# Will this change to a Trainium2 kernel pass its check?

The kernel runs 3 model parts in a row (bertb, ebf, cerebras) on the 8 cores of one Trainium2 chip. It is written with Tile and Bass and kept as a source tree under src/, which a build step joins into one file. The check builds it, runs it in the instruction-level simulator with the race detector on, and compares the outputs with a reference. The source before the change passes.

## The change

~~~diff
--- a/src/common/stream.py
+++ b/src/common/stream.py
@@ -8,6 +8,7 @@
     halves: list
     done: int
     third: tuple = ()
+    offset: int = 0
 def by_chunks(source, k):
     rows = slice(None)
     return [((rows, slice(0, k)), source[:, 0:k]), ((rows, slice(k, None)), source[:, k:])]
@@ -19,11 +20,15 @@
     after: int
     third: tuple
 def place(arena, units):
-    out = {}
+    out, ring = {}, []
     for u, unit in enumerate(units):
         assert len(unit.halves) == 2, unit.name
-        t = arena.place(unit.name, unit.shape, BF16, BASE + u % N_SLOT * SLOT)
-        out[unit.name] = Placed(unit.name, t, u, unit.halves, units[u - N_SLOT].done if u >= N_SLOT else 0, unit.third)
+        after = 0
+        if not unit.offset:
+            after = ring[-N_SLOT].done if len(ring) >= N_SLOT else 0
+            ring.append(unit)
+        offset = unit.offset or BASE + (len(ring) - 1) % N_SLOT * SLOT
+        out[unit.name] = Placed(unit.name, arena.place(unit.name, unit.shape, BF16, offset), u, unit.halves, after, unit.third)
     return out
 def load(nc, s, units):
     for p in units:
--- a/src/ebf/attend.py
+++ b/src/ebf/attend.py
@@ -68,7 +68,7 @@
     tables.load(k, tables.LOG_EXP)
     k.nc.scalar.wait_ge(k.s.pool, n.pool)
     exponential(k, n, 0)
-def emit(k, n):
+def emit(k, n, diagonals):
     nc, s, att, t = k.nc, k.s, k.s.att, k.t
     for h in range(HEADS):
         if h + 1 < HEADS:
@@ -78,11 +78,11 @@
         if h == 0:
             nc.tensor.wait_ge(s.dve, n.dve - 9)
         elif h == 1:
-            conv.taps(k, n.pe, n.dve, 0, 7)
+            conv.taps(k, n.pe, n.dve, diagonals[0], 0, 7)
         elif h == 3:
-            conv.taps(k, n.pe + 2, n.dve + 1, 1, 7)
+            conv.taps(k, n.pe + 2, n.dve + 1, diagonals[1], 1, 7)
         elif h == 5:
-            conv.taps(k, n.pe + 3, n.dve + 2, 2, 7)
+            conv.taps(k, n.pe + 3, n.dve + 2, diagonals[2], 2, 7)
         elif h == 7:
             conv.project(k, n.pe + 4, n.dve + 3, 0, 7)
         turn(k, n, h)
--- a/src/ebf/conv.py
+++ b/src/ebf/conv.py
@@ -3,9 +3,10 @@
 from src.common.types import ALU
 from src.common.vec import column
 from src.ebf.config import MID, NEAR, TAPS
-def taps(k, pe, dve, g, bank):
+def taps(k, pe, dve, pool, g, bank):
     nc, s, t = k.nc, k.s, k.t
     nc.tensor.wait_ge(s.dve, dve)
+    nc.tensor.wait_ge(s.pool, pool)
     for c in range(4 * g, 4 * g + 4):
         u = t["uT"][:, c, :].rearrange("p (g q) -> p g q", g=3)
         op = accumulate(nc, k.arena.bank(bank, 128, MID, MID * (c % 4)), [(t["dg7"][:, c, j, :], u[:, :, j : j + NEAR]) for j in range(TAPS)])
--- a/src/ebf/merge.py
+++ b/src/ebf/merge.py
@@ -44,6 +44,7 @@
     nc, s, t = k.nc, k.s, k.t
     nc.tensor.wait_ge(s.dve, n.dve)
     nc.tensor.wait_ge(s.act, n.act)
+    nc.tensor.wait_ge(s.pool, n.pool)
     for b in range(2):
         ps = pair(k.arena, 4, 128)[:, b]
         part = slice(384 * b, 384 * b + 384)
@@ -61,7 +62,6 @@
         else:
             nc.vector.wait_ge(s.pe, n.pe + g + 1)
             nc.vector.tensor_copy(out, k.arena.bank(g, 128, 4 * OWN).rearrange("p (c q) -> p c q", c=4)).then_inc(s.dve, 1)
-    nc.tensor.wait_ge(s.pool, n.pool)
     tables.load(k, tables.SILU)
     for i in range(2):
         stream.arrived(nc.tensor, s, k.u[f"ebf_merge{i}"])
--- a/src/ebf/plan.py
+++ b/src/ebf/plan.py
@@ -68,11 +68,11 @@
         window = lambda q: bass.AP(pbpad, pid * -32 + (736 - 256 * (2 - q) + 6 * b * PB), [[1, 40], [PB, 6], [1, D]])
         parts = [(slice(40 * q, 40 * q + 40), window(q)) for q in range(3)]
         return Unit(f"ebf_bias{b}", [LOC, 6, D], parts[0:2], PE_ATTEND + 2 + 4 * b, parts[2])
-    part = lambda b, done: Unit(f"ebf_in{b}", [128, 6, D], by_chunks(w("in", D * b, D * b + D), 3), PE_GATE + done)
+    part = lambda b, done, offset=0: Unit(f"ebf_in{b}", [128, 6, D], by_chunks(w("in", D * b, D * b + D), 3), PE_GATE + done, (), offset)
     out = [
-        Unit("ebf_k", [128, 6, D], by_chunks(w("k", 0, D), 3), PE_KEYS + 7),
-        Unit("ebf_v", [128, 6, D], by_chunks(w("v", 0, D), 3), PE_GATE),
-        part(2, 6), part(3, 12), bias(0), part(0, 19), part(1, 26),
+        Unit("ebf_k", [128, 6, D], by_chunks(w("k", 0, D), 3), PE_KEYS + 7, (), A.DIAG),
+        Unit("ebf_v", [128, 6, D], by_chunks(w("v", 0, D), 3), PE_GATE, (), A.DIAG + A.SLOT),
+        part(2, 6, A.DIAG + 2 * A.SLOT), part(3, 12), bias(0), part(0, 19), part(1, 26),
         Unit("ebf_q", [128, 6, D], by_chunks(w("q", 0, D), 3), PE_SCALE),
         bias(1),
     ]
--- a/src/ebf/taps.py
+++ b/src/ebf/taps.py
@@ -1,17 +1,22 @@
 from src.common.types import ALU
 from src.common.vec import column
 from src.ebf.config import LOC, OWN, own
-def gate(k, n):
+from src.ebf.plan import PE_GATE
+def gate(k, n, lo, hi):
+    k.nc.gpsimd.wait_ge(k.s.pe, PE_GATE + 6)
+    k.nc.gpsimd.wait_ge(k.s.pool, n.pool)
+    diagonals(k, "dg7", column("ebf_taps"), 7, lo, hi)
+    return n._replace(pool=n.pool + hi - lo)
+def merge(k, n):
+    mid = k.t["vec"][:, column("ebf_merge_taps") + 12 : column("ebf_merge_taps") + 24]
+    k.nc.gpsimd.tensor_scalar(mid, mid, 1.0, None, ALU.add).then_inc(k.s.pool, 1)
+    k.nc.gpsimd.wait_ge(k.s.pool, n.pool + 1)
+    diagonals(k, "dg3", column("ebf_merge_taps"), 3, 0, 12)
+    return n._replace(pool=n.pool + 13)
+def query_bias(k, n):
     b_q = k.t["vec"][:, column("ebf_b_q") : column("ebf_b_q") + 6]
     k.nc.vector.tensor_scalar(b_q, b_q, 0.125, None, ALU.mult).then_inc(k.s.dve, 1)
-    diagonals(k, "dg7", column("ebf_taps"), 7)
-    return n._replace(dve=n.dve + 13)
-def merge(k, n):
-    mid = k.t["vec"][:, column("ebf_merge_taps") + 12 : column("ebf_merge_taps") + 24]
-    k.nc.vector.tensor_scalar(mid, mid, 1.0, None, ALU.add).then_inc(k.s.dve, 1)
-    k.nc.vector.wait_ge(k.s.dve, n.dve + 1)
-    diagonals(k, "dg3", column("ebf_merge_taps"), 3)
-    return n._replace(dve=n.dve + 13)
+    return n._replace(dve=n.dve + 1)
 def select(k, n):
     k.nc.gpsimd.memset(k.t["ones_f"][:], 1.0).then_inc(k.s.pool, 1)
     for name, first in (("sel", OWN), ("ha_own", OWN), ("qT", LOC)):
@@ -29,10 +34,10 @@
     for name in ("mT", "hid1T"):
         k.nc.gpsimd.memset(k.t[name][:, :, OWN:], 0.0).then_inc(k.s.pool, 1)
     return n._replace(pool=n.pool + 2)
-def diagonals(k, out, first, taps):
+def diagonals(k, out, first, taps, lo, hi):
     t, shape = k.t, [128, taps, 128]
-    for c in range(12):
+    for c in range(lo, hi):
         tap = t["vec"][:, first + c : first + c + 12 * (taps - 1) + 1 : 12]
         eye = t["ident"][:].unsqueeze(1).broadcast_to(shape)
-        k.nc.vector.tensor_tensor(t[out][:, c], eye, tap.unsqueeze(2).broadcast_to(shape), ALU.mult).then_inc(k.s.dve, 1)
+        k.nc.gpsimd.tensor_tensor(t[out][:, c], eye, tap.unsqueeze(2).broadcast_to(shape), ALU.mult).then_inc(k.s.pool, 1)
 
--- a/src/schedule.py
+++ b/src/schedule.py
@@ -78,8 +78,7 @@
     n = norms.norm_a(k, n)
     exchange.grant(k, "kv_free", pe=projected)
     normed = n.dve
-    n = taps.gate(k, n)
-    n = taps.merge(k, n)
+    n = taps.query_bias(k, n)
     before_up = n
     ffn.up(k, n, normed)
     n = ffn.down(k, before_up)
@@ -91,8 +90,9 @@
     ebf_project.send(k, n)
     n = taps.prob_rows(k, n)
     n = norms.norm_m0(k, n, bertb_plan.PE_END)
-    output.send(k, n)
     exchange.grant(k, "hand_free", dve=n.dve)
+    n = taps.gate(k, n, 0, 4)
+    first = n.pool
     n = gate.up(k, n)
     n = ebf_project.queries(k, n)
     queries = n
@@ -100,7 +100,11 @@
     ebf_attend.begin(k, queries._replace(pe=n.pe))
     n = gate.gains(k, n)
     n = taps.late_pads(k, n)
-    n = ebf_attend.emit(k, n)
+    rest = n.pool
+    n = taps.gate(k, n, 4, 12)
+    n = taps.merge(k, n)
+    n = ebf_attend.emit(k, n, (first, rest + 4, rest + 8))
+    output.send(k, n)
     n = cer_load.zero(k, n)
     cer_load.rows(k, n, pid)
     stream.load(k.nc, k.s, [u for u in k.u.values() if u.after > ebf_plan.PE_ATTEND])
~~~

## Review

The diff moves the diagonal tables from the vector engine to gpsimd, moves output.send behind ebf_attend.emit, and places three ebf units at A.DIAG. This read starts from the hunks in src/schedule.py. In which order do the stages stand around taps.gate, output.send and emit, and which counts does each hand on?

~~~text
$ cat -n src/schedule.py | sed -n '52,131p'
52	    nc, s, t = k.nc, k.s, k.t
53	    n = consts.emit(nc, s, Counts(), k.arena, t)
54	    early = [u for u in k.u.values() if not u.after]
55	    stream.load(nc, s, early[:6])
56	    load.rows_sync(k)
57	    load.own_sync(k, pid)
58	    stream.load(nc, s, early[6:])
59	    vec.load(nc, s, k.ins, t["vec_rows"])
60	    cer_load.columns(k, pid)
61	    ebf_load.position_bias(k)
62	    n = project.frames(k, n)
63	    n = project.emit(k, n)
64	    n = project.half_of_b(k, n)
65	    n = attend_order.emit(k, n)
66	    n = ffn.pads(k, n)
67	    n = mix.send_segs(k, n)
68	    n = mix.send_rest(k, n)
69	    padded = n.pool
70	    n = ffn.zero_rows(k, n)
71	    load.late_sync(k)
72	    ebf_load.rows(k, n.pool)
73	    ffn.residual(k)
74	    n = vec.transpose(nc, s, n, k.arena, t["vec_rows"], t["ident"], t["vec"], 4)
75	    n = ffn.project(k, n, padded)
76	    stream.load(nc, s, [u for u in k.u.values() if 0 < u.after <= ebf_plan.PE_ATTEND])
77	    projected = n.pe
78	    n = norms.norm_a(k, n)
79	    exchange.grant(k, "kv_free", pe=projected)
80	    normed = n.dve
81	    n = taps.gate(k, n)
82	    n = taps.merge(k, n)
83	    before_up = n
84	    ffn.up(k, n, normed)
85	    n = ffn.down(k, before_up)
86	    n = norms.norm_m1(k, n, bertb_plan.PE_DOWN + 1)
87	    return taps.select(k, n)
88	def ebf(k, n, pid):
89	    n = norm_in.emit(k, n)
90	    n = ebf_project.keys_values(k, n)
91	    ebf_project.send(k, n)
92	    n = taps.prob_rows(k, n)
93	    n = norms.norm_m0(k, n, bertb_plan.PE_END)
94	    output.send(k, n)
95	    exchange.grant(k, "hand_free", dve=n.dve)
96	    n = gate.up(k, n)
97	    n = ebf_project.queries(k, n)
98	    queries = n
99	    n = gate.scale(k, n)
100	    ebf_attend.begin(k, queries._replace(pe=n.pe))
101	    n = gate.gains(k, n)
102	    n = taps.late_pads(k, n)
103	    n = ebf_attend.emit(k, n)
104	    n = cer_load.zero(k, n)
105	    cer_load.rows(k, n, pid)
106	    stream.load(k.nc, k.s, [u for u in k.u.values() if u.after > ebf_plan.PE_ATTEND])
107	    n = merge.project(k, n)
108	    n = merge.emit(k, n)
109	    n = fold.bias_column(k, n)
110	    column = n.dve
111	    n = mlp.norm_m(k, n)
112	    normed = n.dve
113	    n = fold.keys_queries(k, n, column, 3)
114	    n = mlp.turn(k, n, normed)
115	    before_up = n
116	    mlp.up(k, n, n.dve)
117	    n = fold.weights(k, n, "kq", ebf_plan.PE_NORM_M + 1)
118	    n = mlp.down(k, before_up._replace(dve=n.dve))
119	    n = hand.norm_rows(k, n)
120	    normed = n.dve
121	    n = fold.values(k, n, 1)
122	    n = hand.send(k, n, normed)
123	    n = fold.weights(k, n, "v", ebf_plan.PE_HAND + 1)
124	    exchange.grant(k, "cer_free", dve=n.dve)
125	    ebf_output.send(k, n)
126	    exchange.collect(k, "out0", output.SENDS, k.s.done[0], k.dram["y0"])
127	    exchange.close(k, n, k.s.done[0])
128	    return n
129	def cerebras(k, n, pid):
130	    n = cer_load.masks(k, n)
131	    cer_load.residual(k, pid)
~~~

The order is printed: taps.gate for 0 to 4 follows norm_m0, the rest follows late_pads, and line 54 collects units whose after is zero. With an offset, place now gives after zero. From the plan hunk in the diff: which counts, tiles and units does src/ebf/plan.py set, and what is A.DIAG beside the tile placements?

~~~text
$ cat -n src/ebf/plan.py | sed -n '1,80p'
1	from concourse import bass
2	from src.bertb import plan as before
3	from src.common import arena as A
4	from src.common.stream import Unit, by_chunks
5	from src.common.types import BF16, F32
6	from src.ebf.config import D, LOC, MID, OWN
7	PE_NORM = before.PE_END
8	PE_KEYS = PE_NORM + 2
9	PE_GATE = PE_KEYS + 8
10	PE_QUERIES = PE_GATE + 26
11	PE_SCALE = PE_QUERIES + 6
12	PE_ATTEND = PE_SCALE + 1
13	PE_PROJECT = PE_ATTEND + 6
14	PE_MERGE = PE_PROJECT + 9
15	PE_NORM_M = PE_MERGE + 4
16	PE_UP = PE_NORM_M + 3
17	PE_DOWN = PE_UP + 12
18	PE_HAND = PE_DOWN + 1
19	PE_END = PE_HAND + 2
20	B_V, B_MERGE, B_DOWN = 0, 768, 1536
21	PB = 1552
22	def tensors(arena):
23	    diagonals = A.table(arena, A.DIAG, A.WORK, [("dg7", [128, 12, 7, 128], BF16, 0), ("dg3", [128, 12, 3, 128], BF16, 21504)])
24	    return diagonals | A.table(
25	        arena, A.WORK, A.END,
26	        [
27	            ("rows1", [128, 2304], BF16, 0),
28	            ("mixn", [128, D], BF16, 4608),
29	            ("mixT1", [128, 6, LOC], BF16, 6144),
30	            ("aT", [128, 12, LOC], BF16, 9632),
31	            ("uT", [128, 12, LOC], BF16, 12512),
32	            ("cT", [128, 12, LOC], BF16, 15392),
33	            ("sq", [128, 12, LOC], BF16, 18272),
34	            ("mean_g", [128, LOC], F32, 21152),
35	            ("var_g", [LOC, 2], F32, 21632),
36	            ("diag_g", [LOC, LOC], F32, 27840),
37	            ("gated", [128, 12, MID], BF16, 22112),
38	            ("pairT", [128, 12, MID], BF16, 24576),
39	            ("mT", [128, 12, 128], BF16, 15392),
40	            ("ones_f", [128, 128], F32, 74592),
41	            ("prob", [128, 2, D], BF16, 29344),
42	            ("probT", [128, 2, 6, 128], BF16, 32416),
43	            ("key_all", [128, 8, 6, OWN], BF16, 35648),
44	            ("value_all", [128, 6, D], BF16, 44864),
45	            ("xhat", [LOC, D], BF16, 54080),
46	            ("haT", [128, 6, LOC], BF16, 55616),
47	            ("hgT", [128, 6, LOC], BF16, 57056),
48	            ("key_own", [128, 6, OWN], BF16, 58496),
49	            ("value_own", [OWN, D], BF16, 59648),
50	            ("qT", [128, 6, 128], BF16, 61184),
51	            ("x2", [OWN, D], BF16, 65792),
52	            ("xhat2", [OWN, D], BF16, 67328),
53	            ("h2T", [128, 6, OWN], BF16, 68864),
54	            ("hid1T", [128, 12, 128], BF16, 18464),
55	            ("y1", [OWN, D], BF16, 61184),
56	            ("hand_all", [128, 8, 6, 32], BF16, 62720),
57	            ("max_sum", [LOC, 24], F32, 28320),
58	            ("sel", [LOC, 128], BF16, 74336),
59	            ("ha_own", [128, 6, 128], BF16, 68672),
60	            ("xhat3", [32, D], BF16, 54080),
61	            ("hand_own", [128, 6, 32], BF16, 58496),
62	        ],
63	    )
64	def units(ins, pbpad, pid):
65	    w = lambda name, c0, c1: ins[f"ebf_w_{name}"][:, c0:c1].rearrange("(k p) n -> p k n", p=128)
66	    rows = lambda name, r0, r1: ins[f"ebf_w_{name}"][r0:r1, :].rearrange("(k p) n -> p k n", p=128)
67	    def bias(b):
68	        window = lambda q: bass.AP(pbpad, pid * -32 + (736 - 256 * (2 - q) + 6 * b * PB), [[1, 40], [PB, 6], [1, D]])
69	        parts = [(slice(40 * q, 40 * q + 40), window(q)) for q in range(3)]
70	        return Unit(f"ebf_bias{b}", [LOC, 6, D], parts[0:2], PE_ATTEND + 2 + 4 * b, parts[2])
71	    part = lambda b, done: Unit(f"ebf_in{b}", [128, 6, D], by_chunks(w("in", D * b, D * b + D), 3), PE_GATE + done)
72	    out = [
73	        Unit("ebf_k", [128, 6, D], by_chunks(w("k", 0, D), 3), PE_KEYS + 7),
74	        Unit("ebf_v", [128, 6, D], by_chunks(w("v", 0, D), 3), PE_GATE),
75	        part(2, 6), part(3, 12), bias(0), part(0, 19), part(1, 26),
76	        Unit("ebf_q", [128, 6, D], by_chunks(w("q", 0, D), 3), PE_SCALE),
77	        bias(1),
78	    ]
79	    for b in range(2):
80	        out.append(Unit(f"ebf_out{b}", [128, 6, D], by_chunks(rows("out", D * b, D * b + D), 3), PE_PROJECT + 3))
~~~

In src/ebf/plan.py line 23 the tables dg7 and dg3 fill the range from A.DIAG to A.WORK: dg7 holds 12 x 7 x 128 x 2 = 21504 bytes, dg3 9216 behind it. The three moved units therefore share bytes with both tables. From A.DIAG and the stream hunk: who else is placed at DIAG, SLOT, BASE or WORK, and who passes after or calls stream.load or place?

~~~text
$ grep -rnE '\bDIAG\b|\bSLOT\b|N_SLOT|\bBASE\b|A\.WORK|^WORK|A\.END|stream\.(load|place|arrived)|\bearly\b|\.after\b|def (place|load|arrived|table)\b|dg7|dg3' src
src/ebf/mlp.py:35:            stream.arrived(nc.tensor, s, w)
src/ebf/mlp.py:51:            stream.arrived(nc.tensor, s, w)
src/ebf/project.py:16:    stream.arrived(nc.tensor, s, k.u["ebf_k"])
src/ebf/project.py:42:        stream.arrived(nc.tensor, s, w)
src/ebf/project.py:72:    stream.arrived(nc.tensor, s, w)
src/ebf/merge.py:23:    stream.arrived(nc.tensor, s, w)
src/ebf/merge.py:55:            op = accumulate(nc, k.arena.bank(g, 128, OWN, OWN * (c % 4)), [(t["dg3"][:, c, j, :], x[:, :, j : j + 32]) for j in range(3)])
src/ebf/merge.py:67:        stream.arrived(nc.tensor, s, k.u[f"ebf_merge{i}"])
src/ebf/gate.py:19:            stream.arrived(nc.tensor, s, w)
src/ebf/plan.py:23:    diagonals = A.table(arena, A.DIAG, A.WORK, [("dg7", [128, 12, 7, 128], BF16, 0), ("dg3", [128, 12, 3, 128], BF16, 21504)])
src/ebf/plan.py:25:        arena, A.WORK, A.END,
src/ebf/conv.py:11:        op = accumulate(nc, k.arena.bank(bank, 128, MID, MID * (c % 4)), [(t["dg7"][:, c, j, :], u[:, :, j : j + NEAR]) for j in range(TAPS)])
src/ebf/conv.py:23:        stream.arrived(nc.tensor, s, k.u[f"ebf_out{b}"])
src/ebf/taps.py:7:    diagonals(k, "dg7", column("ebf_taps"), 7)
src/ebf/taps.py:13:    diagonals(k, "dg3", column("ebf_merge_taps"), 3)
src/ebf/attend.py:13:        stream.arrived(nc.tensor, s, bias)
src/schedule.py:27:        early, late = t | cer_plan.early(arena), cer_plan.tensors(arena)
src/schedule.py:28:        t = early | late
src/schedule.py:33:        first = [x[:] for x in early.values()] + [arena.psum[:]] + [dram[x][:] for x in ("y1", "y1_all", "xpad", "pbpad")]
src/schedule.py:37:            k.u.update(stream.place(arena, bertb_plan.units(ins) + ebf_plan.units(ins, dram["pbpad"], pid) + cer_plan.units(ins, pid)))
src/schedule.py:54:    early = [u for u in k.u.values() if not u.after]
src/schedule.py:55:    stream.load(nc, s, early[:6])
src/schedule.py:58:    stream.load(nc, s, early[6:])
src/schedule.py:76:    stream.load(nc, s, [u for u in k.u.values() if 0 < u.after <= ebf_plan.PE_ATTEND])
src/schedule.py:106:    stream.load(k.nc, k.s, [u for u in k.u.values() if u.after > ebf_plan.PE_ATTEND])
src/common/arena.py:2:BASE = 16512
src/common/arena.py:3:SLOT = 9216
src/common/arena.py:4:N_SLOT = 11
src/common/arena.py:5:CONST = BASE + N_SLOT * SLOT
src/common/arena.py:7:DIAG = CONST + CONST_BYTES
src/common/arena.py:9:WORK = DIAG + DIAG_BYTES
src/common/arena.py:15:        stack.enter_context(nc.sbuf_tensor("slab", [128, END - BASE], U8))
src/common/arena.py:18:    def place(self, name, shape, dtype, offset):
src/common/arena.py:19:        assert BASE <= offset and offset % 32 == 0, (name, offset)
src/common/arena.py:25:def table(arena, base, limit, rows):
src/common/stream.py:2:from src.common.arena import BASE, N_SLOT, SLOT
src/common/stream.py:21:def place(arena, units):
src/common/stream.py:25:        t = arena.place(unit.name, unit.shape, BF16, BASE + u % N_SLOT * SLOT)
src/common/stream.py:26:        out[unit.name] = Placed(unit.name, t, u, unit.halves, units[u - N_SLOT].done if u >= N_SLOT else 0, unit.third)
src/common/stream.py:28:def load(nc, s, units):
(61 lines in all)
~~~

The grep lists stream.load only at lines 55, 58, 76 and 106 of src/schedule.py, and N_SLOT = 11 slots; plan.py, conv.py and merge.py are the files naming dg7 or dg3 outside taps.py. From the stream hunk: which engine and semaphore does load use for each unit, how does it wait on after, and does arrived rely on u or on the order of the loads?

~~~text
$ cat -n src/common/stream.py | sed -n '1,60p'
1	from typing import NamedTuple
2	from src.common.arena import BASE, N_SLOT, SLOT
3	from src.common.sems import N_LOAD
4	from src.common.types import BF16
5	class Unit(NamedTuple):
6	    name: str
7	    shape: list
8	    halves: list
9	    done: int
10	    third: tuple = ()
11	def by_chunks(source, k):
12	    rows = slice(None)
13	    return [((rows, slice(0, k)), source[:, 0:k]), ((rows, slice(k, None)), source[:, k:])]
14	class Placed(NamedTuple):
15	    name: str
16	    tensor: object
17	    number: int
18	    halves: list
19	    after: int
20	    third: tuple
21	def place(arena, units):
22	    out = {}
23	    for u, unit in enumerate(units):
24	        assert len(unit.halves) == 2, unit.name
25	        t = arena.place(unit.name, unit.shape, BF16, BASE + u % N_SLOT * SLOT)
26	        out[unit.name] = Placed(unit.name, t, u, unit.halves, units[u - N_SLOT].done if u >= N_SLOT else 0, unit.third)
27	    return out
28	def load(nc, s, units):
29	    for p in units:
30	        if p.after:
31	            nc.sync.wait_ge(s.pe, p.after)
32	        if p.number >= N_LOAD:
33	            nc.sync.wait_ge(s.load[p.number % N_LOAD], 32 * (p.number // N_LOAD))
34	        for index, source in p.halves:
35	            nc.sync.dma_start(out=p.tensor[index], in_=source).then_inc(s.load[p.number % N_LOAD], 16)
36	        if p.third:
37	            nc.sync.dma_start(out=p.tensor[p.third[0]], in_=p.third[1]).then_inc(s.first[p.name], 16)
38	def arrived(engine, s, p):
39	    engine.wait_ge(s.load[p.number % N_LOAD], 32 * (p.number // N_LOAD + 1))
40	    if p.third:
41	        engine.wait_ge(s.first[p.name], 16)
~~~

The DIAG range begins at CONST + CONST_BYTES in src/common/arena.py. From output.send, moved in the diff, and pool, on which the taps now count: where are units built and what are their done values, which lines increment or wait on s.pool, and what does gpsimd carry?

~~~text
$ grep -rnE 'gpsimd|s\.pool|pool=|\bUnit\(' src
src/ebf/output.py:4:    k.nc.gpsimd.wait_ge(k.s.dve, n.dve)
src/ebf/output.py:5:    k.nc.gpsimd.wait_ge(k.s.act, n.act)
src/ebf/norm_in.py:21:    return n._replace(dve=n.dve + 10, pool=n.pool + 2, act=n.act + 6, pe=n.pe + 2)
src/ebf/hand.py:7:    nc.gpsimd.wait_ge(s.tx, 112)
src/ebf/hand.py:8:    nc.gpsimd.wait_ge(s.dve, n.dve)
src/ebf/hand.py:9:    nc.gpsimd.wait_ge(s.act, n.act)
src/ebf/hand.py:15:    return n._replace(dve=n.dve + 4, pool=n.pool + 2)
src/ebf/hand.py:26:    nc.gpsimd.wait_ge(s.dve, n.dve + 1)
src/ebf/mlp.py:15:    return n._replace(dve=n.dve + 4, pool=n.pool + 2, act=n.act + 1)
src/ebf/project.py:45:        nc.tensor.wait_ge(s.pool, n.pool)
src/ebf/project.py:58:    nc.gpsimd.wait_ge(s.tx, 48)
src/ebf/project.py:61:        nc.gpsimd.wait_ge(s.dve, n.dve - 2 + 2 * i)
src/ebf/project.py:62:        nc.gpsimd.wait_ge(s.act, n.act - 3 + 2 * i)
src/ebf/project.py:66:        nc.gpsimd.wait_ge(s.act if i else s.dve, n.act if i else n.dve - 1)
src/ebf/merge.py:64:    nc.tensor.wait_ge(s.pool, n.pool)
src/ebf/gate.py:28:    return n._replace(pe=n.pe + 26, act=n.act + 24, dve=n.dve + 5, pool=n.pool + 1)
src/ebf/gate.py:51:    nc.gpsimd.wait_ge(s.dve, n.dve + 4)
src/ebf/gate.py:52:    nc.gpsimd.tensor_tensor(t["var_g"][:, 1:2], t["var_g"][:, 0:1], t["par"][0:LOC, 4:5], ALU.pow).then_inc(s.pool, 1)
src/ebf/gate.py:53:    nc.vector.wait_ge(s.pool, n.pool + 1)
src/ebf/plan.py:70:        return Unit(f"ebf_bias{b}", [LOC, 6, D], parts[0:2], PE_ATTEND + 2 + 4 * b, parts[2])
src/ebf/plan.py:71:    part = lambda b, done: Unit(f"ebf_in{b}", [128, 6, D], by_chunks(w("in", D * b, D * b + D), 3), PE_GATE + done)
src/ebf/plan.py:73:        Unit("ebf_k", [128, 6, D], by_chunks(w("k", 0, D), 3), PE_KEYS + 7),
src/ebf/plan.py:74:        Unit("ebf_v", [128, 6, D], by_chunks(w("v", 0, D), 3), PE_GATE),
src/ebf/plan.py:76:        Unit("ebf_q", [128, 6, D], by_chunks(w("q", 0, D), 3), PE_SCALE),
src/ebf/plan.py:80:        out.append(Unit(f"ebf_out{b}", [128, 6, D], by_chunks(rows("out", D * b, D * b + D), 3), PE_PROJECT + 3))
src/ebf/plan.py:81:    out.append(Unit("ebf_o", [128, 6, D], by_chunks(w("o", 0, D), 3), PE_MERGE))
src/ebf/plan.py:83:        out.append(Unit(f"ebf_merge{b}", [128, 6, D], by_chunks(rows("merge", D * b, D * b + D), 3), PE_NORM_M))
src/ebf/plan.py:85:        out.append(Unit(f"ebf_up{b}", [128, 6, D], by_chunks(w("mup", D * b, D * b + D), 3), PE_UP + 6 * b + 6))
src/ebf/plan.py:87:        out.append(Unit(f"ebf_down{b}", [128, 6, D], by_chunks(rows("mdown", D * b, D * b + D), 3), PE_HAND))
src/ebf/taps.py:16:    k.nc.gpsimd.memset(k.t["ones_f"][:], 1.0).then_inc(k.s.pool, 1)
src/ebf/taps.py:18:        k.nc.gpsimd.memset(k.t[name][..., first:], 0.0).then_inc(k.s.pool, 1)
src/ebf/taps.py:19:    k.nc.gpsimd.wait_ge(k.s.pool, n.pool + 4)
src/ebf/taps.py:20:    k.nc.gpsimd.tensor_copy(k.t["sel"][:, 0:OWN].rearrange("p (g q) -> p g q", g=3), own(k.t["ident"][0:LOC, 0:LOC])).then_inc(k.s.pool, 1)
src/ebf/taps.py:21:    return n._replace(pool=n.pool + 5)
src/ebf/taps.py:23:    k.nc.gpsimd.wait_ge(k.s.pool, n.pool)
src/ebf/taps.py:24:    k.nc.gpsimd.memset(k.t["prob"][96:128], 0.0).then_inc(k.s.pool, 1)
src/ebf/taps.py:25:    k.nc.gpsimd.wait_ge(k.s.pool, n.pool + 1)
src/ebf/taps.py:26:    return n._replace(pool=n.pool + 1)
src/ebf/taps.py:28:    k.nc.gpsimd.wait_ge(k.s.dve, n.dve)
src/ebf/taps.py:30:        k.nc.gpsimd.memset(k.t[name][:, :, OWN:], 0.0).then_inc(k.s.pool, 1)
(148 lines in all)
~~~

In src/common/stream.py, semaphore and wait follow p.number modulo N_LOAD: a unit numbered N_LOAD or more waits on the same semaphore for the unit N_LOAD numbers before it, so units of one remainder have to be loaded in the order of their numbers. The grep was cut at 40 of 148 lines. From bertb_plan.units in line 37 of src/schedule.py: how many units precede ebf_k, with which done values, and which tiles does that plan place below WORK?

~~~text
$ cat -n src/bertb/plan.py | sed -n '1,80p'
1	from concourse import bass
2	from src.bertb.config import D, HALF, LOC, T, WIDE
3	from src.common import arena as A
4	from src.common.stream import Unit, by_chunks
5	from src.common.types import BF16, F32
6	PAD = T + 8
7	def tensors(arena):
8	    first = [
9	        ("xs", [128, 10, D], BF16, 0),
10	        ("xT", [128, 6, PAD], BF16, 15360),
11	        ("wkqv", [128, 3, 6, 192], BF16, 30816),
12	        ("ka", [128, T], BF16, 42336),
13	        ("kb", [128, T], BF16, 44896),
14	        ("qa", [128, T], BF16, 47456),
15	        ("qbn", [64, PAD], BF16, 50016),
16	        ("qb", [128, 8 * HALF], BF16, 52608),
17	        ("vab", [128, 10, 2, 128], BF16, 54080),
18	        ("recv", [128, 8, WIDE], BF16, 59200),
19	        ("rows0", [128, 2112], BF16, 62272),
20	        ("own", [120, 2, D], BF16, 67136),
21	        ("gm_bm", [120, 2, D], BF16, 70208),
22	        ("pm", [128, 12], F32, 73280),
23	        ("nm", [128, 16], BF16, 73344),
24	        ("y0a", [128, 384], BF16, 73568),
25	        ("y0b", [120, D], BF16, 75104),
26	    ]
27	    over_xs = [
28	        ("pt", [128, 4, 512], BF16, 0),
29	        ("mixa", [64, PAD], BF16, 4096),
30	        ("send", [128, 8, LOC], BF16, 6688),
31	        ("rinv", [64, 512], F32, 9632),
32	        ("kept", [64, 2, 480], F32, 11680),
33	    ]
34	    ffn = [
35	        ("zhat0", [128, 384], BF16, 15392),
36	        ("zhat1", [120, D], BF16, 16896),
37	        ("x1T", [128, 6, WIDE], BF16, 18432),
38	        ("hidT", [128, 24, WIDE], BF16, 20736),
39	        ("tmp0", [128, 384], F32, 15392),
40	        ("gm_bm0", [128, 2, 384], BF16, 33024),
41	        ("tmp1", [120, D], F32, 29952),
42	    ]
43	    return A.table(arena, A.WORK, A.END, first + over_xs + ffn)
44	PE_PROJECT, PE_ATTEND, PE_VEC, PE_OUT, PE_NORM, PE_UP, PE_DOWN, PE_END = 1, 17, 20, 23, 25, 29, 53, 58
45	ATT = {"sc": 48, "mx": 48, "nm": 16, "rw": 16, "rc": 5, "st": 50, "ex": 50, "av": 50, "mv": 5}
46	B_KQV, B_O, B_DOWN = 0, 576, 1344
47	def units(ins):
48	    wo, up, down = ins["bertb_w_o"], ins["bertb_w_up"], ins["bertb_w_down"]
49	    lo, hi = slice(0, 64), slice(64, 128)
50	    out = []
51	    for h in range(2):
52	        a = bass.AP(wo, 128 * h * D, [[D, 64], [192 * D, 4], [1, D]])
53	        b = bass.AP(wo, 64 * D, [[D, 64], [192 * D, 4], [1, D]])
54	        out.append(Unit(f"bertb_wo{h}", [128, 4, D], [(lo, a), (hi, b)], PE_NORM))
55	    for b in range(4):
56	        src = up[:, 768 * b : 768 * b + 768].rearrange("(k p) n -> p k n", p=128)
57	        out.append(Unit(f"bertb_up{b}", [128, 6, 768], by_chunks(src, 3), PE_UP + 6 * b + 6))
58	    for b in range(4):
59	        src = down[768 * b : 768 * b + 768, :].rearrange("(k p) n -> p k n", p=128)
60	        out.append(Unit(f"bertb_down{b}", [128, 6, D], by_chunks(src, 3), PE_DOWN + b + 2))
61	    return out
~~~

The semaphore of a load is chosen with N_LOAD from src/common/sems.py, and the first grep was cut at 40 of 61 lines, before the bertb and cerebras files could be seen. From N_LOAD and A.DIAG: what is N_LOAD, how large are CONST_BYTES and DIAG_BYTES, and which further lines place tables by base?

~~~text
$ grep -rnE 'N_LOAD *=|_BYTES|A\.table\(|A\.[A-Z]+|^[A-Z]+ = .*|arena\.place\(|^    def (send|up)|^def send' src/common
src/common/norm.py:3:REGION = 16
src/common/arena.py:2:BASE = 16512
src/common/arena.py:3:SLOT = 9216
src/common/arena.py:5:CONST = BASE + N_SLOT * SLOT
src/common/arena.py:6:CONST_BYTES = 4096
src/common/arena.py:7:DIAG = CONST + CONST_BYTES
src/common/arena.py:8:DIAG_BYTES = 30720
src/common/arena.py:9:WORK = DIAG + DIAG_BYTES
src/common/arena.py:10:END = 229344
src/common/arena.py:11:BANK = 512
src/common/arena.py:32:        out[name] = arena.place(name, shape, dtype, base + offset)
src/common/stream.py:25:        t = arena.place(unit.name, unit.shape, BF16, BASE + u % N_SLOT * SLOT)
src/common/tables.py:2:GELU = "gelu_apprx_tanh_and_others"
src/common/tables.py:3:SILU = "silu_and_others"
src/common/consts.py:5:    return A.table(
src/common/consts.py:6:        arena, A.CONST, A.DIAG,
src/common/exchange.py:3:ARRIVED = 16
src/common/sems.py:2:N_LOAD = 8
src/common/sems.py:16:ATT = ("sc", "mx", "nm", "rw", "rc", "st", "ex", "av", "mv")
src/common/sems.py:17:RX = ("mix0a", "mix0b", "mix0c", "key0", "key1", "val0", "val1", "hand", "seg2", "mix2a", "mix2b", "row2a", "row2b", "sum2a", "sum2b", "out0", "out1", "out2a", "out2b", "kv_free", "hand_free", "cer_free")
src/common/sems.py:18:FIRST = ("pid", "wk", "wq", "wv", "x0", "x1", "x2", "x3", "x4", "vec", "row", "rows0", "xpad", "own", "bcast", "bcast0", "pbpad", "row1", "row2", "vec2", "xs2", "ebf_bias0", "ebf_bias1")
src/common/types.py:7:ALU = mybir.AluOpType
src/common/types.py:8:ACT = mybir.ActivationFunctionType
src/common/types.py:9:AX = mybir.AxisListType
src/common/vec.py:2:COLUMNS = [
~~~

The bertb plan holds 10 units, so ebf_k, ebf_v and ebf_in2 are numbers 10 to 12 and ebf_in3 takes ring slot 10; N_LOAD is 8, bytes at WORK start behind DIAG. Gate.up counts one pool increment (src/ebf/gate.py line 28 in the grep). From PE_GATE + 6 in taps.gate: who makes that increment, and does PE wait on it before its sixth count?

~~~text
$ cat -n src/ebf/gate.py | sed -n '1,66p'
1	from src.common import hidden, stream
2	from src.common.mm import accumulate, cols
3	from src.common.types import ACT, ALU
4	from src.common.vec import column
5	from src.ebf.config import CH, EPS, LOC
6	ORDER = tuple(range(12, 24)) + tuple(range(12))
7	SUM_AT, VAR_AT = 13, 20
8	def up(k, n):
9	    nc, s, t = k.nc, k.s, k.t
10	    bias = cols(t["vec"], column("ebf_b_in"), 24)
11	    for i, h in enumerate(ORDER):
12	        if i == SUM_AT:
13	            sum_channels(k, n)
14	            center(k, n)
15	        if i == VAR_AT:
16	            variance(k, n)
17	        w = k.u[f"ebf_in{h // 6}"]
18	        if h % 6 == 0:
19	            stream.arrived(nc.tensor, s, w)
20	        if i < 4:
21	            nc.tensor.wait_ge(s.dve, n.dve - 6)
22	            nc.tensor.wait_ge(s.act, n.act)
23	        ps, free = k.arena.bank(i % 4, 128, LOC), (s.act, n.act + i - 3) if i >= 4 else None
24	        weights = lambda c: w.tensor[:, c, 128 * (h % 6) : 128 * (h % 6) + 128]
25	        dst = t["uT"][:, h - 12, :] if h >= 12 else t["aT"][:, h, :]
26	        pairs, pe = [(weights(c), t["hgT"][:, c, :]) for c in range(6)], n.pe + i + 1 + (i >= SUM_AT) + (i >= VAR_AT)
27	        hidden.chunk(k, ps, pairs, free, pe, dst, ACT.Gelu_apprx_tanh, bias[h])
28	    return n._replace(pe=n.pe + 26, act=n.act + 24, dve=n.dve + 5, pool=n.pool + 1)
29	def sum_channels(k, n):
30	    k.nc.tensor.wait_ge(k.s.act, n.act + 12)
31	    k.nc.tensor.wait_ge(k.s.dve, n.dve)
32	    ones = k.t["ones"][:, 0:128]
33	    accumulate(k.nc, k.arena.bank(4, 128, LOC), [(ones, k.t["uT"][:, c, :]) for c in range(12)]).then_inc(k.s.pe, 1)
34	def everywhere(stat):
35	    return stat.unsqueeze(1).broadcast_to([128, 12, LOC])
36	def center(k, n):
37	    nc, s, t = k.nc, k.s, k.t
38	    nc.vector.wait_ge(s.pe, n.pe + SUM_AT + 1)
39	    nc.vector.tensor_scalar(t["mean_g"][:], k.arena.bank(4, 128, LOC), 1.0 / CH, None, ALU.mult).then_inc(s.dve, 1)
40	    nc.vector.wait_ge(s.dve, n.dve + 1)
41	    nc.vector.tensor_tensor(t["cT"][:], t["uT"][:], everywhere(t["mean_g"][:]), ALU.subtract).then_inc(s.dve, 1)
42	    nc.vector.wait_ge(s.dve, n.dve + 2)
43	    nc.vector.tensor_tensor(t["sq"][:], t["cT"][:], t["cT"][:], ALU.mult).then_inc(s.dve, 1)
44	def variance(k, n):
45	    nc, s, t = k.nc, k.s, k.t
46	    nc.tensor.wait_ge(s.dve, n.dve + 3)
47	    var = k.arena.bank(5, LOC, 1)
48	    accumulate(nc, var, [(t["sq"][:, c, :], t["ones"][:, 0:1]) for c in range(12)]).then_inc(s.pe, 1)
49	    nc.vector.wait_ge(s.pe, n.pe + VAR_AT + 2)
50	    nc.vector.tensor_scalar(t["var_g"][:, 0:1], var, 1.0 / CH, EPS, ALU.mult, ALU.add).then_inc(s.dve, 1)
51	    nc.gpsimd.wait_ge(s.dve, n.dve + 4)
52	    nc.gpsimd.tensor_tensor(t["var_g"][:, 1:2], t["var_g"][:, 0:1], t["par"][0:LOC, 4:5], ALU.pow).then_inc(s.pool, 1)
53	    nc.vector.wait_ge(s.pool, n.pool + 1)
54	    nc.vector.tensor_scalar(t["diag_g"][:], t["ident"][0:LOC, 0:LOC], t["var_g"][:, 1:2], None, ALU.mult).then_inc(s.dve, 1)
55	def scale(k, n):
56	    nc, s, t = k.nc, k.s, k.t
57	    nc.tensor.wait_ge(s.dve, n.dve)
58	    rstd = k.arena.bank(4, 128, LOC)
59	    accumulate(nc, rstd, [(t["ones_f"][0:LOC, :], t["diag_g"][:])]).then_inc(s.pe, 1)
60	    nc.vector.wait_ge(s.pe, n.pe + 1)
61	    nc.vector.tensor_tensor(t["cT"][:], t["cT"][:], everywhere(rstd), ALU.mult).then_inc(s.dve, 1)
62	    return n._replace(pe=n.pe + 1, dve=n.dve + 1)
63	def gains(k, n):
64	    nc, s, t = k.nc, k.s, k.t
65	    gain, bias = cols(t["vec"], column("ebf_g_s"), 12), cols(t["vec"], column("ebf_b_s"), 12)
66	    nc.vector.wait_ge(s.dve, n.dve)
~~~

The pool increment in gate.up is the power at line 52, reached after PE count VAR_AT + 2; of the first six PE chunks, the first waits for the load of ebf_in2 (lines 18-19), the first four wait on dve and act in lines 20-22, and the next two take an act count in line 23; none of these waits names a pool count. From output.send, now behind emit: what does it read, which tx counts do it and the other senders wait on, and which gpsimd lines follow?

~~~text
$ grep -rnE '\btx\b|def (send|grant|collect|close|rows|zero|late_pads|columns|masks)\b|y0[ab]?"|pbpad|DIAG|exchange\.(send|put|share|grant|row)|SENDS' src
src/ebf/output.py:2:SENDS = 3
src/ebf/output.py:3:def send(k, n):
src/ebf/norm_in.py:7:    x = t["y0b"][:]
src/ebf/hand.py:7:    nc.gpsimd.wait_ge(s.tx, 112)
src/ebf/hand.py:16:def send(k, n, dve):
src/ebf/hand.py:25:    exchange.granted(k, "hand_free")
src/ebf/project.py:56:def send(k, n):
src/ebf/project.py:58:    nc.gpsimd.wait_ge(s.tx, 48)
src/ebf/project.py:59:    exchange.granted(k, "kv_free")
src/ebf/merge.py:50:        accumulate(nc, ps, [(t["sel"][:], t["y0b"][:, part])], stop=False)
src/ebf/plan.py:23:    diagonals = A.table(arena, A.DIAG, A.WORK, [("dg7", [128, 12, 7, 128], BF16, 0), ("dg3", [128, 12, 3, 128], BF16, 21504)])
src/ebf/plan.py:64:def units(ins, pbpad, pid):
src/ebf/plan.py:68:        window = lambda q: bass.AP(pbpad, pid * -32 + (736 - 256 * (2 - q) + 6 * b * PB), [[1, 40], [PB, 6], [1, D]])
src/ebf/taps.py:27:def late_pads(k, n):
src/ebf/load.py:4:    nc, s, pad, pb = k.nc, k.s, k.dram["pbpad"], k.ins["ebf_pos_bias"]
src/ebf/load.py:6:        nc.sync.dma_start(out=pad[:, lo:hi], in_=pb[:, src : src + hi - lo]).then_inc(s.first["pbpad"], 16)
src/ebf/load.py:7:    nc.sync.wait_ge(s.first["pbpad"], 48)
src/ebf/load.py:8:def rows(k, pool):
src/schedule.py:29:        shapes = {"y0": [1280, 768], "y1": [768, 768], "y1_all": [256, 768], "xpad": [264, 768], "pbpad": [12, ebf_plan.PB]}
src/schedule.py:33:        first = [x[:] for x in early.values()] + [arena.psum[:]] + [dram[x][:] for x in ("y1", "y1_all", "xpad", "pbpad")]
src/schedule.py:34:        with tc.tile_critical(name="bertb_ebf", done={(d0, 1): [dram["y0"][:]], (d0, 2): first}):
src/schedule.py:37:            k.u.update(stream.place(arena, bertb_plan.units(ins) + ebf_plan.units(ins, dram["pbpad"], pid) + cer_plan.units(ins, pid)))
src/schedule.py:41:        store(nc, tc, pid, [(outs[0][:, :], dram["y0"][:, :])])
src/schedule.py:79:    exchange.grant(k, "kv_free", pe=projected)
src/schedule.py:95:    exchange.grant(k, "hand_free", dve=n.dve)
src/schedule.py:124:    exchange.grant(k, "cer_free", dve=n.dve)
src/schedule.py:126:    exchange.collect(k, "out0", output.SENDS, k.s.done[0], k.dram["y0"])
src/schedule.py:136:    exchange.collect(k, "out1", ebf_output.SENDS, k.s.done[1], k.dram["y1"])
src/schedule.py:141:    exchange.leave(k, 15, output.SENDS + ebf_output.SENDS + 2)
src/common/arena.py:7:DIAG = CONST + CONST_BYTES
src/common/arena.py:8:DIAG_BYTES = 30720
src/common/arena.py:9:WORK = DIAG + DIAG_BYTES
src/common/consts.py:6:        arena, A.CONST, A.DIAG,
src/common/exchange.py:5:    k.nc.gpsimd.remote_dma_broadcast_einops(out, in_, remote_sem=k.s.rx[sem], local_sem=k.s.tx, rearrange=pattern)
src/common/exchange.py:7:    k.nc.gpsimd.remote_dma_broadcast_einops(out, in_, remote_sem=k.s.rx[sem], local_sem=k.s.tx, repeat=pattern, sizes=sizes or None)
src/common/exchange.py:8:def grant(k, sem, pe=0, dve=0):
src/common/exchange.py:22:        def send(out, in_, sem):
src/common/exchange.py:27:def collect(k, sem, count, done, buffer):
src/common/exchange.py:33:def close(k, n, done):
src/common/exchange.py:40:    k.nc.gpsimd.wait_ge(k.s.tx, ARRIVED * broadcasts)
(57 lines in all)
~~~

The broadcasts in src/common/exchange.py lines 5 and 7 run on gpsimd with local semaphore tx, hand waits for tx 112, and pbpad is awaited on sync in src/ebf/load.py line 7; 40 of 57 lines printed. From emit in the diff: which pool, dve and pe counts do exponential, turn and the tap calls wait on, and which does emit return?

~~~text
$ cat -n src/ebf/attend.py | sed -n '28,96p'
28	    softmax.neg_max(nc, t["max_sum"][:, h : h + 1], ps[0:LOC], att["nm"])
29	def exponential(k, n, h):
30	    nc, att, t = k.nc, k.s.att, k.t
31	    nc.scalar.wait_ge(att["nm"], ATT["nm"] + h + 1)
32	    if h >= 2:
33	        nc.scalar.wait_ge(att["st"], ATT["st"] + h - 1)
34	    neg, total = t["max_sum"][:, h : h + 1], t["max_sum"][:, 12 + h : 13 + h]
35	    softmax.exponential(nc, t["prob"][0:LOC, h % 2, :], k.arena.bank(2 * (h % 2), LOC, 768), neg, total, att["ex"])
36	def turn(k, n, h):
37	    nc, att, t = k.nc, k.s.att, k.t
38	    copied = "rc" if h % 2 else "mx"
39	    nc.tensor.wait_ge(att["ex"], ATT["ex"] + h + 1)
40	    if h >= 2:
41	        nc.tensor.wait_ge(att[copied], ATT[copied] + h // 2)
42	    for g in range(6):
43	        op = nc.tensor.transpose(k.arena.bank16(4 + h % 2, 128, 128, 128 * g), t["prob"][:, h % 2, 128 * g : 128 * g + 128], t["ident"][:])
44	    op.then_inc(att["st"], 1)
45	def copy(k, n, h):
46	    engine = k.nc.scalar if h % 2 else k.nc.vector
47	    att, t = k.s.att, k.t
48	    engine.wait_ge(att["st"], ATT["st"] + h + 1)
49	    if h >= 2:
50	        engine.wait_ge(att["av"], ATT["av"] + h - 1)
51	    dst, src = t["probT"][:, h % 2].rearrange("p g q -> p (g q)"), k.arena.bank16(4 + h % 2, 128, 768)
52	    if h % 2:
53	        k.nc.scalar.copy(dst, src).then_inc(att["rc"], 1)
54	    else:
55	        k.nc.vector.tensor_copy(dst, src).then_inc(att["mx"], 1)
56	def product(k, n, h):
57	    nc, s, att, t = k.nc, k.s, k.s.att, k.t
58	    if h in (0, 6):
59	        nc.tensor.wait_ge(s.rx[f"val{h // 6}"], 16)
60	    copied = "rc" if h % 2 else "mx"
61	    nc.tensor.wait_ge(att[copied], ATT[copied] + h // 2 + 1)
62	    ps = k.arena.bank(6, 128, HEAD, HEAD * h)
63	    accumulate(nc, ps, [(t["probT"][:, h % 2, g, :], t["value_all"][:, g, HEAD * h : HEAD * h + HEAD]) for g in range(6)]).then_inc(att["av"], 1)
64	def begin(k, n):
65	    k.nc.tensor.wait_ge(k.s.act, n.act)
66	    score(k, n, 0)
67	    score(k, n, 1)
68	    tables.load(k, tables.LOG_EXP)
69	    k.nc.scalar.wait_ge(k.s.pool, n.pool)
70	    exponential(k, n, 0)
71	def emit(k, n):
72	    nc, s, att, t = k.nc, k.s, k.s.att, k.t
73	    for h in range(HEADS):
74	        if h + 1 < HEADS:
75	            exponential(k, n, h + 1)
76	        if h + 2 < HEADS:
77	            score(k, n, h + 2)
78	        if h == 0:
79	            nc.tensor.wait_ge(s.dve, n.dve - 9)
80	        elif h == 1:
81	            conv.taps(k, n.pe, n.dve, 0, 7)
82	        elif h == 3:
83	            conv.taps(k, n.pe + 2, n.dve + 1, 1, 7)
84	        elif h == 5:
85	            conv.taps(k, n.pe + 3, n.dve + 2, 2, 7)
86	        elif h == 7:
87	            conv.project(k, n.pe + 4, n.dve + 3, 0, 7)
88	        turn(k, n, h)
89	        copy(k, n, h)
90	        if h == 8:
91	            nc.tensor.wait_ge(s.dve, n.dve + 6)
92	        if h:
93	            product(k, n, h - 1)
94	    product(k, n, HEADS - 1)
95	    sums = t["max_sum"][:, 12:24]
96	    nc.vector.wait_ge(att["ex"], ATT["ex"] + HEADS)
~~~

In src/ebf/attend.py, heads 0 to 11 use the att semaphores; line 69 waits for the pool count of queries and the printed heads raise no pool count. From cer_load.zero and cer_load.rows, which follow output.send in the diff: where are they defined, which memory is zeroed, and which tiles of the cer plan lie over DIAG or over offsets above 70000?

~~~text
$ grep -rnE 'cer_load( |$)|import .*as cer|def (zero|rows|early)\b|A\.[A-Z]+(, A\.|,$)|, 7[0-9]{4}\)|s\.tx, |\.memset\(|y0a|A\.DIAG|arena\.DIAG' src
src/ebf/hand.py:7:    nc.gpsimd.wait_ge(s.tx, 112)
src/ebf/project.py:58:    nc.gpsimd.wait_ge(s.tx, 48)
src/ebf/plan.py:23:    diagonals = A.table(arena, A.DIAG, A.WORK, [("dg7", [128, 12, 7, 128], BF16, 0), ("dg3", [128, 12, 3, 128], BF16, 21504)])
src/ebf/plan.py:25:        arena, A.WORK, A.END,
src/ebf/plan.py:40:            ("ones_f", [128, 128], F32, 74592),
src/ebf/plan.py:58:            ("sel", [LOC, 128], BF16, 74336),
src/ebf/taps.py:16:    k.nc.gpsimd.memset(k.t["ones_f"][:], 1.0).then_inc(k.s.pool, 1)
src/ebf/taps.py:18:        k.nc.gpsimd.memset(k.t[name][..., first:], 0.0).then_inc(k.s.pool, 1)
src/ebf/taps.py:24:    k.nc.gpsimd.memset(k.t["prob"][96:128], 0.0).then_inc(k.s.pool, 1)
src/ebf/taps.py:30:        k.nc.gpsimd.memset(k.t[name][:, :, OWN:], 0.0).then_inc(k.s.pool, 1)
src/ebf/load.py:8:def rows(k, pool):
src/schedule.py:4:from src.cerebras import attend as cer_attend
src/schedule.py:6:from src.cerebras import load as cer_load
src/schedule.py:7:from src.cerebras import mlp as cer_mlp
src/schedule.py:8:from src.cerebras import out as cer_out
src/schedule.py:9:from src.cerebras import output as cer_output
src/schedule.py:10:from src.cerebras import plan as cer_plan
src/schedule.py:11:from src.cerebras import project as cer_project
src/common/consts.py:6:        arena, A.CONST, A.DIAG,
src/common/consts.py:23:    nc.vector.memset(t["rows0"][:], 0.0).then_inc(s.dve, 1)
src/common/consts.py:24:    nc.vector.memset(t["vec_rows"][:], 0.0).then_inc(s.dve, 1)
src/common/consts.py:25:    nc.vector.memset(t["ones"][:], 1.0).then_inc(s.dve, 1)
src/common/consts.py:26:    nc.vector.memset(t["par"][:, 4:5], -0.5).then_inc(s.dve, 1)
src/common/consts.py:27:    nc.gpsimd.memset(t["ident"][:], 0.0).then_inc(s.pool, 1)
src/common/consts.py:28:    nc.gpsimd.memset(t["flip"][:], 0.0).then_inc(s.pool, 1)
src/common/exchange.py:5:    k.nc.gpsimd.remote_dma_broadcast_einops(out, in_, remote_sem=k.s.rx[sem], local_sem=k.s.tx, rearrange=pattern)
src/common/exchange.py:7:    k.nc.gpsimd.remote_dma_broadcast_einops(out, in_, remote_sem=k.s.rx[sem], local_sem=k.s.tx, repeat=pattern, sizes=sizes or None)
src/common/exchange.py:40:    k.nc.gpsimd.wait_ge(k.s.tx, ARRIVED * broadcasts)
src/cerebras/plan.py:15:def early(arena):
src/cerebras/plan.py:17:        arena, A.WORK, A.END,
src/cerebras/plan.py:26:        arena, A.WORK, A.END,
src/cerebras/load.py:12:def zero(k, n):
src/cerebras/load.py:14:    k.nc.gpsimd.memset(k.t["rows2"][:], 0.0).then_inc(k.s.pool, 1)
src/cerebras/load.py:16:def rows(k, n, pid):
src/cerebras/load.py:25:    nc.gpsimd.memset(mask[:, 0:2, :], 0.0).then_inc(s.pool, 1)
src/bertb/attend_order.py:33:        nc.vector.memset(k.t["mixa"][:, edge], 0.0)
src/bertb/output.py:5:    y0a, y0b, out = k.t["y0a"], k.t["y0b"], k.dram["y0"]
src/bertb/output.py:8:            to_rank0(out[64 * rank : 64 * rank + 64, 384 * b : 384 * b + 384], y0a[64 * b : 64 * b + 64, :], "out0")
src/bertb/project.py:12:        nc.gpsimd.memset(t[name][64:128, :], 0.0).then_inc(s.pool, 1)
src/bertb/project.py:15:        nc.gpsimd.memset(t["vab"][:, :, head, HEAD:], 1.0).then_inc(s.pool, 1)
(51 lines in all)
~~~

The grep places zero and rows at src/cerebras/load.py lines 12 and 16 and the sent tiles y0a and y0b at src/bertb/output.py line 5; cer tables start at WORK, while the tile extents there stay unread. With PE's pool wait raised in merge.emit: does zero or rows wait for a count that only merge could give?

~~~text
$ cat -n src/cerebras/load.py | sed -n '1,40p'
1	from concourse import bass
2	from src.cerebras.config import COLS, MASKED, T
3	from src.cerebras.plan import B_DOWN, B_O, B_V
4	from src.common.types import ALU
5	from src.common.vec import column
6	def columns(k, pid):
7	    for name in ("cerebras_b_q", "cerebras_b_k"):
8	        c = column(name)
9	        for i, first in enumerate((pid % 2 * 256, 128)):
10	            row = k.t["vec_rows"][c % 128 + i : c % 128 + i + 1, c // 128, :]
11	            k.nc.sync.dma_start(out=row, in_=k.ins[name][bass.ds(first, 128)].unsqueeze(0)).then_inc(k.s.first["vec2"], 16)
12	def zero(k, n):
13	    k.nc.gpsimd.wait_ge(k.s.dve, n.dve)
14	    k.nc.gpsimd.memset(k.t["rows2"][:], 0.0).then_inc(k.s.pool, 1)
15	    return n._replace(pool=n.pool + 1)
16	def rows(k, n, pid):
17	    nc, t, ins = k.nc, k.t["rows2"], k.ins
18	    nc.sync.wait_ge(k.s.pool, n.pool)
19	    for i, first in enumerate((pid % 2 * 256, 128)):
20	        nc.sync.dma_start(out=t[0:1, B_V + 128 * i : B_V + 128 * i + 128], in_=ins["cerebras_b_v"][bass.ds(first, 128)].unsqueeze(0)).then_inc(k.s.first["row2"], 16)
21	    for col, name in ((B_O, "cerebras_b_o"), (B_DOWN, "cerebras_b_down")):
22	        nc.sync.dma_start(out=t[0:1, col : col + COLS], in_=ins[name][:].unsqueeze(0)).then_inc(k.s.first["row2"], 16)
23	def masks(k, n):
24	    nc, s, mask, par = k.nc, k.s, k.t["mask"], k.t["par"]
25	    nc.gpsimd.memset(mask[:, 0:2, :], 0.0).then_inc(s.pool, 1)
26	    nc.gpsimd.wait_ge(s.pool, n.pool + 1)
27	    for i in range(2):
28	        nc.gpsimd.affine_select(
29	            out=mask[:, i, :], in_=mask[:, i, :], compare_op=ALU.is_ge, fill=MASKED, base=128 * i, pattern=[[-1, T]], channel_multiplier=1
30	        ).then_inc(s.pool, 1)
31	    nc.vector.wait_ge(s.pool, n.pool + 3)
32	    nc.vector.tensor_scalar(mask[:, 2, :], mask[:, 0, :], par[:, 1:2], None, ALU.mult).then_inc(s.dve, 1)
33	    nc.vector.wait_ge(s.dve, n.dve + 1)
34	    nc.vector.scalar_tensor_tensor(mask[:, 2, :], mask[:, 1, :], par[:, 0:1], mask[:, 2, :], ALU.mult, ALU.add).then_inc(s.dve, 1)
35	    return n._replace(pool=n.pool + 3, dve=n.dve + 2)
36	def residual(k, pid):
37	    k.nc.sync.wait_ge(k.s.rx["seg2"], 16)
38	    rows = k.dram["y1_all"][:, bass.ds(pid % 4 * COLS, COLS)].rearrange("(i p) n -> p i n", p=128)
39	    k.nc.sync.dma_start(out=k.t["xs2"][:], in_=rows).then_inc(k.s.first["xs2"], 16)
~~~

No: src/cerebras/load.py line 13 holds gpsimd only for the dve count reached by emit, and line 18 holds sync only for zero's pool count; neither asks for a count from merge. The offsets, counts and queue orders read show no hazard that fires. Does the check confirm that the changed kernel passes?

## Verdict

1. Memory. ebf_k, ebf_v and ebf_in2 occupy DIAG bytes 0-27648; dg7 takes 0-21504, dg3 21504-30720 (plan.py:23). Vector order no longer matters there: gpsimd waits for PE_GATE + 6. ORDER in gate.py:6 starts with ebf_in2, and line 26 counts its chunks 1 to 6, so its reads, and by PE order those of ebf_k and ebf_v, are over.
2. Deadlock at that wait. The gpsimd power, gate.py:51-52, queues behind it, but PE needs that power only after VAR_AT; chunks 1 to 4 wait on dve and act, chunk 1 also on its load, and chunks 5 and 6 on act.
3. Loads. With 10 bertb units, numbers 10-13 are early and stay in numeric order, so stream.py:32-33 waits on units already issued. The ring keeps 11 slots; ebf_bias0 waits for bertb's PE_NORM. Its pbpad source is awaited at load.py:7.
4. Tap reads. emit passes first, rest + 4 and rest + 8, matching groups of four chunks; dg3 is covered by the pool wait raised ahead of merge.py:55.
5. That raised wait includes cer_load.zero, behind output.send; load.py:13 in cerebras needs only emit's dve count. No cycle appears.
6. Late output.send: ebf placements do not reach y0a or y0b by the printed offsets. Cer tile extents, the send's waits and emit's return were not read; this weighs most among the open points, but likely holds.
7. Outcome: passes.

Forecast: passes.

## The check

~~~text
tile_stack_bertb_ebf_cerebras.py: 48 modules, 2176 lines
Relative error of output 0 in the simulator: 3.541e-03
Relative error of output 1 in the simulator: 5.658e-03
Relative error of output 2 in the simulator: 6.468e-03
1 passed
~~~

## What the pass rests on

The check printed 1 passed, with errors of 3.541e-03, 5.658e-03 and 6.468e-03. PE reads dg7, which gpsimd now writes, and the diff adds a pool wait to taps in src/ebf/conv.py. Does that file hold any other order between the matmul and the writes of dg7, and how is the added line written?

~~~text
$ cat -n src/ebf/conv.py | sed -n '1,40p'
1	from src.common import stream
2	from src.common.mm import accumulate, cols
3	from src.common.types import ALU
4	from src.common.vec import column
5	from src.ebf.config import MID, NEAR, TAPS
6	def taps(k, pe, dve, pool, g, bank):
7	    nc, s, t = k.nc, k.s, k.t
8	    nc.tensor.wait_ge(s.dve, dve)
9	    nc.tensor.wait_ge(s.pool, pool)
10	    for c in range(4 * g, 4 * g + 4):
11	        u = t["uT"][:, c, :].rearrange("p (g q) -> p g q", g=3)
12	        op = accumulate(nc, k.arena.bank(bank, 128, MID, MID * (c % 4)), [(t["dg7"][:, c, j, :], u[:, :, j : j + NEAR]) for j in range(TAPS)])
13	    op.then_inc(s.pe, 1)
14	    nc.vector.wait_ge(s.pe, pe + 1)
15	    chunks = slice(4 * g, 4 * g + 4)
16	    a = t["aT"][:, chunks, :].rearrange("p c (g q) -> p c g q", g=3)[:, :, :, 3:37]
17	    conv = k.arena.bank(bank, 128, 4 * MID).rearrange("p (c g q) -> p c g q", c=4, g=3)
18	    nc.vector.tensor_tensor(t["gated"][:, chunks, :].rearrange("p c (g q) -> p c g q", g=3), a, conv, ALU.mult).then_inc(s.dve, 1)
19	def project(k, pe, gated, g, bank):
20	    nc, s, t = k.nc, k.s, k.t
21	    bias = cols(t["vec"], column("ebf_b_out"), 6)
22	    nc.tensor.wait_ge(s.dve, gated)
23	    for b in range(2):
24	        stream.arrived(nc.tensor, s, k.u[f"ebf_out{b}"])
25	    for m in range(3 * g, 3 * g + 3):
26	        w = lambda c: k.u[f"ebf_out{c // 6}"].tensor[:, c % 6, 128 * m : 128 * m + 128]
27	        op = accumulate(nc, k.arena.bank(bank, 128, MID, MID * (m % 3)), [(w(c), t["gated"][:, c, :]) for c in range(12)])
28	    op.then_inc(s.pe, 1)
29	    nc.vector.wait_ge(s.pe, pe + 1)
30	    for m in range(3 * g, 3 * g + 3):
31	        nc.vector.tensor_scalar(t["pairT"][:, 6 + m, :], k.arena.bank(bank, 128, MID, MID * (m % 3)), bias[m], None, ALU.add).then_inc(s.dve, 1)
~~~

In src/ebf/conv.py line 9 is the one wait on pool, and the matmul of line 12 reads dg7 straight after it. Line 8 waits on dve, which the diagonals no longer raise. With line 9 alone removed, does the check report an unordered access to dg7, or does some other wait still cover it?

Line 9 of src/ebf/conv.py guards the read of dg7 by PE in line 12. gpsimd writes chunks 4 to 11 after late_pads, and the attention heads in src/ebf/attend.py offer PE no later pool wait in the lines read. Group 0 stays ordered through the pool wait of ACT in begin and the ex semaphore before turn. Groups 1 and 2 should then read dg7 with no order after the gpsimd multiplies, which likely shows as a data race, or as a bad read if PE arrives first.

~~~diff
--- a/src/ebf/conv.py
+++ b/src/ebf/conv.py
@@ -6,7 +6,6 @@
 def taps(k, pe, dve, pool, g, bank):
     nc, s, t = k.nc, k.s, k.t
     nc.tensor.wait_ge(s.dve, dve)
-    nc.tensor.wait_ge(s.pool, pool)
     for c in range(4 * g, 4 * g + 4):
         u = t["uT"][:, c, :].rearrange("p (g q) -> p g q", g=3)
         op = accumulate(nc, k.arena.bank(bank, 128, MID, MID * (c % 4)), [(t["dg7"][:, c, j, :], u[:, :, j : j + NEAR]) for j in range(TAPS)])
~~~

data race: the race detector likely names dg7, between a gpsimd tensor_tensor from taps.py and a PE matmul of conv.py in group 1 or 2; a bad read of dg7 is the lesser possibility.

~~~text
tile_stack_bertb_ebf_cerebras.py: 48 modules, 2175 lines
E   concourse.bass_interp.WorkerRaceCondition: Worker process crashed during simulation: 1 (exit code 1), 4 (exit code 1), 5 (exit code 1), 6 (exit code 1), 8 (exit code 1)
E   Worker 1 raised bass_rust.RaceCondition: Single-core race (core 0)
E   READ(timed_kernel/dg7_133) without proper synchronization with prior op WRITE(timed_kernel/dg7_133) which is Pool instruction #54, but this READ is only synchronized with Pool instructions through #51.
E   Prior Instruction I-2263 :  PL TensorTensor wait:S[pool]>=48 out=[dt.bfloat16@timed_kernel/dg7_133_set+3584:[[10752, 128], [1, 896]]] in=[dt.bfloat16@timed_kernel/ident_94_set:[[128, 128], [0, 7], [1, 128]], dt.float32@timed_kernel/vec_97_set+156:[[384, 128], [12, 7], [0, 128]]] op=AluOpType.mult  update:S[pool]++1 layer=timed_kernel
E   Current Instruction I-2405 :  PE Matmult wait:S[dve]>=93 out=[dt.float32@psum_set+3584:[[4096, 128], [1, 102]]] in=[dt.bfloat16@timed_kernel/uT_139_set+480:[[1440, 128], [40, 3], [1, 34]], dt.bfloat16@timed_kernel/dg7_133_set+3584:[[10752, 128], [1, 128]]] start_tensor_calc=True stop_tensor_calc=False tile_size=(128, 128) tile_position=(0, 0)  layer=timed_kernel
E   Prior WRITE AP: PhysicalAccessPattern(ap=[[10752, 128], [1, 896]], offset=3584, dtype=dt.bfloat16, dynamic_ap_info=None, memref='timed_kernel/dg7_133', memsetref='timed_kernel/dg7_133_set', shape_register=None, bass_ap=None)
E   Current READ AP: PhysicalAccessPattern(ap=[[10752, 128], [1, 128]], offset=3584, dtype=dt.bfloat16, dynamic_ap_info=None, memref='timed_kernel/dg7_133', memsetref='timed_kernel/dg7_133_set', shape_register=None, bass_ap=None)
E   Shadow view of prior WRITE:1562
E   Shadow view of current READ:1189
E   Prior Instruction Traceback:
E     File "test_sim_stack_bertb_ebf_cerebras.py", line 1161, in test_tile_stack_bertb_ebf_cerebras
E       _rtest()
E     File "test_sim_stack_bertb_ebf_cerebras.py", line 867, in test_tile_stack_bertb_ebf_cerebras
E       _ret = tile_stack_bertb_ebf_cerebras_kernel(tc, ins, outs)
E     File "src/main.py:15, in tile_stack_bertb_ebf_cerebras_kernel
E       schedule__run(tc, ins, outs)
E     File "src/schedule.py:40, in schedule__run
E       n = schedule__ebf(k, n, pid)
E     File "src/schedule.py:104, in schedule__ebf
E       n = ebf_taps__gate(k, n, 4, 12)
E     File "src/ebf/taps.py:8, in ebf_taps__gate
E       ebf_taps__diagonals(k, "dg7", common_vec__column("ebf_taps"), 7, lo, hi)
E     File "src/ebf/taps.py:42, in ebf_taps__diagonals
E       k.nc.gpsimd.tensor_tensor(t[out][:, c], eye, tap.unsqueeze(2).broadcast_to(shape), common_types__ALU.mult).then_inc(k.s.pool, 1)
E   Current Instruction Traceback:
E     File "test_sim_stack_bertb_ebf_cerebras.py", line 1161, in test_tile_stack_bertb_ebf_cerebras
E       _rtest()
E     File "test_sim_stack_bertb_ebf_cerebras.py", line 867, in test_tile_stack_bertb_ebf_cerebras
E       _ret = tile_stack_bertb_ebf_cerebras_kernel(tc, ins, outs)
E     File "src/main.py:15, in tile_stack_bertb_ebf_cerebras_kernel
E       schedule__run(tc, ins, outs)
E     File "src/schedule.py:40, in schedule__run
E       n = schedule__ebf(k, n, pid)
E     File "src/schedule.py:106, in schedule__ebf
E       n = ebf_attend__emit(k, n, (first, rest + 4, rest + 8))
E     File "src/ebf/attend.py:83, in ebf_attend__emit
E       ebf_conv__taps(k, n.pe + 2, n.dve + 1, diagonals[1], 1, 7)
E     File "src/ebf/conv.py:11, in ebf_conv__taps
E       op = common_mm__accumulate(nc, k.arena.bank(bank, 128, ebf_config__MID, ebf_config__MID * (c % 4)), [(t["dg7"][:, c, j, :], u[:, :, j : j + ebf_config__NEAR]) for j in range(ebf_config__TAPS)])
E     File "src/common/mm.py:3, in common_mm__accumulate
E       op = nc.tensor.matmul(out, lhsT, rhs, start=start and i == 0, stop=stop and i == len(pairs) - 1)
E   caused by RuntimeError: in instruction I-2405: OpDebugInfo(OpDebugInfoData { op_name: None, tensorizer_id: None, filename: Some("tile_stack_bertb_ebf_cerebras.py"), lineno: Some(47), bass_funcname: Some("common_mm__accumulate"), kernel_name: Some("test_tile_stack_bertb_ebf_cerebras:timed_kernel"), 
E   (The other workers' errors are in this exception's `raised`, and on stderr.)
1 failed
~~~

## Why

In the changed kernel, gpsimd writes dg7 in diagonals of src/ebf/taps.py, and taps in src/ebf/conv.py holds PE with a wait on s.pool before its matmul; that version passed. With only that wait removed, worker 1 raised a RaceCondition: the PE matmul of group 1, called at src/ebf/attend.py line 83, read dg7 at the offset written by Pool instruction #54 while synchronized only through #51. The runs do not isolate groups 0 and 2, the wait for PE_GATE + 6 before the DIAG bytes are reused, the earlier pool wait in src/ebf/merge.py, or the later output.send. The group 1 read of dg7 held where PE in taps waited on the semaphore its writer raises, dve before the change and pool after it, and failed where gpsimd wrote but PE there waited only on dve.

Read before the verdict: src/schedule.py:52-131, src/ebf/plan.py:1-80, src/common/stream.py:1-60, src/bertb/plan.py:1-80, src/ebf/gate.py:1-66, src/ebf/attend.py:28-96, src/cerebras/load.py:1-40.
